# Will this change to a Trainium2 kernel pass its check?

The kernel runs 3 model parts in a row (beit, qwen317, starcoder3) on the 8 cores of one Trainium2 chip. It is written with Tile and Bass and kept as a source tree under src/, which a build step joins into one file. The check builds it, runs it in the instruction-level simulator with the race detector on, and compares the outputs with a reference. The source before the change passes.

## The change

~~~diff
--- a/src/beit/up.py
+++ b/src/beit/up.py
@@ -3,12 +3,12 @@
 from src.common import groups, stream, turn, unfold
 from src.common.core import ACTF
 from src.common.order import after
-def begin(k, n, g, w):
+def rows(k, n):
     if n >= 2:
         k.dve.wait_ge(k.s["mm"], UP_GROUP[n - 2] + 1)
-    (u, place), slot = PLACE[n], n % 2
-    at = place * 128
-    unfold.emit(k, k["fc"][:, slot], k[f"fr{u}"][:, :, at : at + 128], KT, f"x.g{u}", 16)
+    u, place = PLACE[n]
+    unfold.emit(k, k["fc"][:, n % 2], k[f"fr{u}"][:, :, place * 128 : place * 128 + 128], KT, f"x.g{u}", 16)
+def begin(k, n, g, w):
     groups.begin(k, g)
     out = groups.pair(k, g)[:, 0:HID]
     if n == 0:
@@ -25,11 +25,12 @@
     sem, _ = groups.free(g)
     after(k.act.activation(out=k["hid"][:, n % 2, :], in_=out, func=ACTF.Gelu_apprx_tanh), k.s["mm"], g + 1).then_inc(k.s[sem], 2)
 def emit(k, n, g, w):
+    rows(k, n)
     begin(k, n, g, w)
     half(k, n, g, 1)
 def turn_hidden(k, n, g, v):
     sem, value = groups.free(g)
     k.pe.wait_ge(k.s[sem], value + 2)
     turn.emit(k, v, k["hidT"][:, n % 2].rearrange("p b t -> p (b t)"), k["hid"][:, n % 2, :], KH)
-UP_GROUP = (0, 2, 4, 5, 18)
+UP_GROUP = (0, 1, 4, 6, 18)
 
--- a/src/qwen317/gate_up.py
+++ b/src/qwen317/gate_up.py
@@ -21,5 +21,5 @@
     sem, value = groups.free(g)
     k.pe.wait_ge(k.s[sem], value + 2)
     turn.emit(k, v, k["qhidT"][:, j, half * 3 : half * 3 + 3, :].rearrange("p b t -> p (b t)"), k["qhid"][:, half, :], 3)
-QKV_GROUP = (6, 9)
+QKV_GROUP = (5, 9)
 
--- a/src/timeline/beit.py
+++ b/src/timeline/beit.py
@@ -64,30 +64,30 @@
         if n == 3:
             mid.total(k, 1, 1)
     consts.table(k, ACTF.Gelu_apprx_tanh)
+    up.rows(k, 0)
+    up.begin(k, 0, 0, 0)
     mid.gather(k, 1, 1, 0)
+    up.half(k, 0, 0, 1)
 def beit_ffn(k):
-    up.emit(k, 0, 0, 0)
     mix.flip(k, 4)
     oproj.emit(k, 4)
+    up.emit(k, 1, 1, 1)
     up.turn_hidden(k, 0, 0, 10)
     mid.total(k, 2, 2)
-    down.emit(k, 0, 1, 10, 5)
-    up.emit(k, 1, 2, 1)
+    down.emit(k, 0, 2, 10, 5)
+    up.turn_hidden(k, 1, 1, 11)
     mid.mean(k, 2, 2)
-    up.turn_hidden(k, 1, 2, 11)
+    down.emit(k, 1, 3, 11, 6)
     mid.gather(k, 2, 2, 1)
-    down.emit(k, 1, 3, 11, 6)
     hand_over(k, 0, 3)
     q_in.mean(k, 0, 3)
     q_in.gather(k, 0, 3, 1)
     hand_over(k, 1, 4)
+    up.rows(k, 2)
     up.begin(k, 2, 4, 2)
     q_in.mean(k, 1, 4)
     up.half(k, 2, 4, 1)
     q_in.gather(k, 1, 4, 2)
-    up.emit(k, 3, 5, 3)
-    consts.table(k, ACTF.Exp)
-    up.turn_hidden(k, 2, 4, 12)
 def hand_over(k, j, u):
     out.total(k, j, u, True)
     q_in.stats(k, j, u)
--- a/src/timeline/qwen317.py
+++ b/src/timeline/qwen317.py
@@ -6,18 +6,21 @@
 from src.starcoder3 import ln_in as s_in
 from src.timeline.outputs import collected
 def qwen_attention(k):
-    q_qkv.matmul(k, 0, 6, 4)
-    q_qkv.rotate(k, 0, 6)
-    down.emit(k, 2, 7, 12, 7)
+    q_qkv.matmul(k, 0, 5, 3)
+    q_qkv.rotate(k, 0, 5)
+    up.emit(k, 3, 6, 4)
+    consts.table(k, ACTF.Exp)
     q_qkv.scale(k, 0)
-    up.turn_hidden(k, 3, 5, 13)
-    q_qkv.turn_rows(k, 0, 14)
-    q_scores.matmul(k, 0, 8, 14)
-    q_scores.exp(k, 0, 8)
+    up.turn_hidden(k, 2, 4, 12)
+    q_qkv.turn_rows(k, 0, 13)
+    q_scores.matmul(k, 0, 7, 13)
+    q_scores.exp(k, 0, 7)
+    down.emit(k, 2, 8, 12, 7)
+    up.turn_hidden(k, 3, 6, 14)
     out.collect(k, 0, 3)
     out.collect(k, 1, 4)
     q_qkv.matmul(k, 1, 9, 5)
-    q_mix.divide(k, 0, 8)
+    q_mix.divide(k, 0, 7)
     q_qkv.rotate(k, 1, 9)
     q_mix.emit(k, 0, 15, 10)
     q_qkv.scale(k, 1)
@@ -33,11 +36,12 @@
     q_oproj.emit(k, 1, 0, 14, 15, 10)
     q_oproj.emit(k, 1, 1, 14, 16, 11)
     mid.gather(k, 3, 5, 2)
-    down.emit(k, 3, 17, 13, 12)
+    down.emit(k, 3, 17, 14, 12)
     q_mid.total(k, 0, 6)
     q_mid.mean(k, 0, 6)
     q_mid.gather(k, 0, 6, 3)
     q_mid.total(k, 1, 7)
+    up.rows(k, 4)
     up.begin(k, 4, 18, 6)
     q_mid.mean(k, 1, 7)
     up.half(k, 4, 18, 1)
~~~

## Review

The diff reorders the beit up, down and qwen matmul groups and renumbers UP_GROUP and QKV_GROUP. This read starts with src/timeline/qwen317.py, a file of the diff: in which order do groups and turns stand on the timeline around the changed hunks?

~~~text
$ cat -n src/timeline/qwen317.py | sed -n '1,70p'
1	from src.beit import down, mid, out, up
2	from src.common import consts
3	from src.common.core import ACTF
4	from src.qwen317 import down as q_down, gate_up, mid as q_mid, mix as q_mix, oproj as q_oproj, out as q_out
5	from src.qwen317 import qkv as q_qkv, scores as q_scores
6	from src.starcoder3 import ln_in as s_in
7	from src.timeline.outputs import collected
8	def qwen_attention(k):
9	    q_qkv.matmul(k, 0, 6, 4)
10	    q_qkv.rotate(k, 0, 6)
11	    down.emit(k, 2, 7, 12, 7)
12	    q_qkv.scale(k, 0)
13	    up.turn_hidden(k, 3, 5, 13)
14	    q_qkv.turn_rows(k, 0, 14)
15	    q_scores.matmul(k, 0, 8, 14)
16	    q_scores.exp(k, 0, 8)
17	    out.collect(k, 0, 3)
18	    out.collect(k, 1, 4)
19	    q_qkv.matmul(k, 1, 9, 5)
20	    q_mix.divide(k, 0, 8)
21	    q_qkv.rotate(k, 1, 9)
22	    q_mix.emit(k, 0, 15, 10)
23	    q_qkv.scale(k, 1)
24	    q_oproj.emit(k, 0, 0, 10, 11, 8)
25	    q_qkv.turn_rows(k, 1, 16)
26	    q_scores.matmul(k, 1, 12, 16)
27	    q_scores.exp(k, 1, 12)
28	    q_oproj.emit(k, 0, 1, 10, 13, 9)
29	    mid.total(k, 3, 5)
30	    q_mix.divide(k, 1, 12)
31	    q_mix.emit(k, 1, 17, 14)
32	    mid.mean(k, 3, 5)
33	    q_oproj.emit(k, 1, 0, 14, 15, 10)
34	    q_oproj.emit(k, 1, 1, 14, 16, 11)
35	    mid.gather(k, 3, 5, 2)
36	    down.emit(k, 3, 17, 13, 12)
37	    q_mid.total(k, 0, 6)
38	    q_mid.mean(k, 0, 6)
39	    q_mid.gather(k, 0, 6, 3)
40	    q_mid.total(k, 1, 7)
41	    up.begin(k, 4, 18, 6)
42	    q_mid.mean(k, 1, 7)
43	    up.half(k, 4, 18, 1)
44	    q_mid.gather(k, 1, 7, 3)
45	    up.turn_hidden(k, 4, 18, 18)
46	    gate_up.rows(k, 0)
47	    down.emit(k, 4, 19, 18, 13)
48	    consts.table(k, ACTF.Silu)
49	def qwen_ffn(k):
50	    gate_up.emit(k, 0, 0, 20, 7)
51	    gate_up.rows(k, 1)
52	    gate_up.emit(k, 0, 1, 21, 7)
53	    gate_up.turn_hidden(k, 0, 0, 20, 19)
54	    gate_up.emit(k, 1, 0, 22, 8)
55	    gate_up.turn_hidden(k, 0, 1, 21, 20)
56	    q_down.emit(k, 0, 0, 23, 20, 14)
57	    q_down.emit(k, 0, 1, 24, 20, 15)
58	    gate_up.turn_hidden(k, 1, 0, 22, 21)
59	    for n in (2, 3):
60	        out.total(k, n, n + 6, False)
61	        out.collect(k, n, n + 6)
62	    gate_up.emit(k, 1, 1, 25, 8)
63	    q_out.total(k, 0, 10)
64	    s_in.stats(k, 0, 10)
65	    gate_up.turn_hidden(k, 1, 1, 25, 22)
66	    s_in.mean(k, 0, 10)
67	    q_down.emit(k, 1, 0, 26, 22, 16, range(0, 3))
68	    collected(k, "y0", "x.y0", 5)
69	    s_in.gather(k, 0, 10, 4)
70	    q_down.emit(k, 1, 0, 26, 22, 16, range(3, 6))
~~~

Lines 9-47 show the old order: qkv group 6, down group 7, scores 8, turn numbers 13, 14, 15, and up item 4 at group 18. The diff touches src/beit/up.py, so the next question is what begin, half and emit wait for.

~~~text
$ cat -n src/beit/up.py | sed -n '1,40p'
1	from src.beit.config import HID, KH, KT, PLACE
2	from src.beit.plan import W_UP
3	from src.common import groups, stream, turn, unfold
4	from src.common.core import ACTF
5	from src.common.order import after
6	def begin(k, n, g, w):
7	    if n >= 2:
8	        k.dve.wait_ge(k.s["mm"], UP_GROUP[n - 2] + 1)
9	    (u, place), slot = PLACE[n], n % 2
10	    at = place * 128
11	    unfold.emit(k, k["fc"][:, slot], k[f"fr{u}"][:, :, at : at + 128], KT, f"x.g{u}", 16)
12	    groups.begin(k, g)
13	    out = groups.pair(k, g)[:, 0:HID]
14	    if n == 0:
15	        k.pe.wait_ge(k.s["c.row2"], 32)
16	    groups.add_row(k, out, k["row_beit_b_up"][:])
17	    k.pe.wait_ge(k.s["uf"], w + 1)
18	    half(k, n, g, 0)
19	def half(k, n, g, part):
20	    out, slot = groups.pair(k, g)[:, 0:HID], n % 2
21	    before = (lambda kt: [stream.need(k, W_UP[kt // 4 * 2 + c]) for c in range(2)]) if n == 0 else None
22	    groups.tokens(k, [out], lambda kt: k["fc"][:, slot, kt, :], lambda kt, _: k["b_wup"][:, kt, :], KT, False, before, range(part * 4, part * 4 + 4))
23	    if part == 0:
24	        return
25	    sem, _ = groups.free(g)
26	    after(k.act.activation(out=k["hid"][:, n % 2, :], in_=out, func=ACTF.Gelu_apprx_tanh), k.s["mm"], g + 1).then_inc(k.s[sem], 2)
27	def emit(k, n, g, w):
28	    begin(k, n, g, w)
29	    half(k, n, g, 1)
30	def turn_hidden(k, n, g, v):
31	    sem, value = groups.free(g)
32	    k.pe.wait_ge(k.s[sem], value + 2)
33	    turn.emit(k, v, k["hidT"][:, n % 2].rearrange("p b t -> p (b t)"), k["hid"][:, n % 2, :], KH)
34	UP_GROUP = (0, 2, 4, 5, 18)
~~~

The diff rewrites src/timeline/beit.py around up.rows, mid.gather and beit_ffn. Question: in which order do the calls stand in that file before the change, and what stands before the first up item?

~~~text
$ cat -n src/timeline/beit.py | sed -n '36,100p'
36	    qkv.copy_out(k, 0)
37	def beit_attention(k):
38	    for head in range(2):
39	        scores.matmul(k, 0, head)
40	        scores.soft(k, 0, head)
41	    for n in range(5):
42	        if n < 4:
43	            scores.matmul(k, n + 1, 0)
44	        if n:
45	            mix.flip(k, n - 1)
46	        if n < 4:
47	            scores.soft(k, n + 1, 0)
48	        if n == 3:
49	            mid.mean(k, 0, 0)
50	        mix.turn_head(k, n, 0)
51	        if n:
52	            oproj.emit(k, n - 1)
53	        if n == 4:
54	            mid.mean(k, 1, 1)
55	        mix.turn_head(k, n, 1)
56	        if n < 4:
57	            scores.matmul(k, n + 1, 1)
58	            scores.soft(k, n + 1, 1)
59	        if n == 2:
60	            mid.total(k, 0, 0)
61	        if n == 3:
62	            mid.gather(k, 0, 0, 0)
63	        mix.emit(k, n)
64	        if n == 3:
65	            mid.total(k, 1, 1)
66	    consts.table(k, ACTF.Gelu_apprx_tanh)
67	    mid.gather(k, 1, 1, 0)
68	def beit_ffn(k):
69	    up.emit(k, 0, 0, 0)
70	    mix.flip(k, 4)
71	    oproj.emit(k, 4)
72	    up.turn_hidden(k, 0, 0, 10)
73	    mid.total(k, 2, 2)
74	    down.emit(k, 0, 1, 10, 5)
75	    up.emit(k, 1, 2, 1)
76	    mid.mean(k, 2, 2)
77	    up.turn_hidden(k, 1, 2, 11)
78	    mid.gather(k, 2, 2, 1)
79	    down.emit(k, 1, 3, 11, 6)
80	    hand_over(k, 0, 3)
81	    q_in.mean(k, 0, 3)
82	    q_in.gather(k, 0, 3, 1)
83	    hand_over(k, 1, 4)
84	    up.begin(k, 2, 4, 2)
85	    q_in.mean(k, 1, 4)
86	    up.half(k, 2, 4, 1)
87	    q_in.gather(k, 1, 4, 2)
88	    up.emit(k, 3, 5, 3)
89	    consts.table(k, ACTF.Exp)
90	    up.turn_hidden(k, 2, 4, 12)
91	def hand_over(k, j, u):
92	    out.total(k, j, u, True)
93	    q_in.stats(k, j, u)
~~~

The new calls put up at groups 0, 1, 4, 6, 18, matching the new UP_GROUP, and qkv item 0 at group 5. Open hazards: counts of uf, mm, turn and free semaphores, and other tables holding old numbers. Where are such tables and the uf semaphore in src?

~~~text
$ grep -rnE '_GROUP|"uf"|_TURN|unfold\.emit|PLACE|"fc"|"ucf"|TURNS|"qfc"' src
src/starcoder3/up.py:7:    unfold.emit(k, k[f"sc{j}"][:], k[f"sr{j}"][:], KT, f"x.s3g{j}", 16)
src/starcoder3/up.py:15:        k.pe.wait_ge(k.s["uf"], w + 1)
src/qwen317/qkv.py:8:    unfold.emit(k, k[f"qc{j}"][:], k[f"qr{j}"][:], KT, f"x.q{j}", 16)
src/qwen317/qkv.py:13:    k.pe.wait_ge(k.s["uf"], w + 1)
src/qwen317/gate_up.py:7:    k.dve.wait_ge(k.s["mm"], QKV_GROUP[j] + 1)
src/qwen317/gate_up.py:8:    unfold.emit(k, k[f"qc{j}"][:], k[f"qr{j}"][:], KT, f"x.qf{j}", 16)
src/qwen317/gate_up.py:11:    k.pe.wait_ge(k.s["uf"], w + 1)
src/qwen317/gate_up.py:24:QKV_GROUP = (6, 9)
src/common/order.py:4:SHARED = RING + ("mm", "tp", "tb", "uf", "ow.pe", "ow.dv", "ow.pl") + tuple(f"ls{n}" for n in range(PARTS)) + ("hs0", "hs1")
src/common/unfold.py:6:    after(i, k.s[recv], count).then_inc(k.s["uf"], 1)
src/beit/down.py:1:from src.beit.config import KH, PLACE
src/beit/down.py:14:    u, at = PLACE[n][0], PLACE[n][1] * 128
src/beit/config.py:8:PLACE = ((0, 0), (1, 0), (2, 0), (2, 1), (3, 0))
src/beit/plan.py:14:FFN = [("fc", (128, 2, KT, 128), BF), ("hid", (128, 2, HID), BF), ("hidT", (128, 2, KH, 128), BF)]
src/beit/up.py:1:from src.beit.config import HID, KH, KT, PLACE
src/beit/up.py:8:        k.dve.wait_ge(k.s["mm"], UP_GROUP[n - 2] + 1)
src/beit/up.py:9:    (u, place), slot = PLACE[n], n % 2
src/beit/up.py:11:    unfold.emit(k, k["fc"][:, slot], k[f"fr{u}"][:, :, at : at + 128], KT, f"x.g{u}", 16)
src/beit/up.py:17:    k.pe.wait_ge(k.s["uf"], w + 1)
src/beit/up.py:22:    groups.tokens(k, [out], lambda kt: k["fc"][:, slot, kt, :], lambda kt, _: k["b_wup"][:, kt, :], KT, False, before, range(part * 4, part * 4 + 4))
src/beit/up.py:34:UP_GROUP = (0, 2, 4, 5, 18)
src/beit/oproj.py:1:from src.beit.config import PLACE
src/beit/oproj.py:13:    u, at = PLACE[n][0], PLACE[n][1] * 128
~~~

In the old order up item 3 is unfolded as w=3 ahead of qkv item 0 at w=4, and the diff swaps them. This read of src/common/unfold.py, imported by up.py, is to show which engine unfolds, what uf counts, and what it waits for.

~~~text
$ cat -n src/common/unfold.py | sed -n '1,40p'
1	from src.common.core import CORES
2	from src.common.order import after
3	def emit(k, dst, every, blocks, recv, count):
4	    src = every.rearrange("p r (k t) -> p k r t", k=blocks)
5	    i = k.dve.tensor_copy(out=dst.rearrange("p k (r t) -> p k r t", r=CORES), in_=src)
6	    after(i, k.s[recv], count).then_inc(k.s["uf"], 1)
~~~

The group numbers of down, qkv and scores move in the diff, so src/common/groups.py, imported by up.py, decides banks and free counts. Question: which bank does group g take, and what does begin wait for?

~~~text
$ cat -n src/common/groups.py | sed -n '1,70p'
1	from src.common.order import RING
2	USED = 7
3	def pair(k, g):
4	    return k.ps[g % 3]
5	def free(g):
6	    return RING[g % 3], 2 * (USED + g // 3)
7	def begin(k, g):
8	    sem, value = free(g)
9	    k.pe.wait_ge(k.s[sem], value)
10	def tokens(k, outs, lhs, rhs, kt, first=True, before=None, steps=None):
11	    for i in steps or range(kt):
12	        if before:
13	            before(i)
14	        for n, out in enumerate(outs):
15	            last = k.pe.matmul(out, lhs(i), rhs(i, n), start=first and i == 0, stop=i == kt - 1)
16	    if i == kt - 1:
17	        last.then_inc(k.s["mm"], 1)
18	def add_row(k, out, row):
19	    k.pe.matmul(out, k["ones"][:, 0:128], row, start=True, stop=False)
~~~

Groups rotate over three ps pairs, and begin waits for the release three groups earlier; the PE waits on uf seen so far take position w+1. Open: tiles fc, hid, fr2 and their neighbours, now written or read at other times. The grep named src/beit/plan.py line 14; where do these tiles lie?

~~~text
$ cat -n src/beit/plan.py | sed -n '1,60p'
1	from src.beit.config import HEADS, HID, KH, KT, T, TILES, UNITS
2	from src.common import arena, stream
3	from src.common.core import BF, F32
4	WEIGHTS = [("b_wqkv", (128, 3, KT, 128), BF), ("b_wo", (128, 1024), BF), ("b_wup", (128, KT, HID), BF), ("b_wdn", (128, KH, 1024), BF)]
5	OWNED = [("xo", (128, TILES, 128), BF), ("xb", (128, TILES, 128), F32), ("y0", (128, TILES, 128), BF), ("bl", (128, 128), F32), ("bm", (128, 128), F32)]
6	FIRST = [
7	    ("x", (128, TILES, 1024), BF), ("xn", (128, 2, 1024), BF), ("hc", (128, TILES, KT, 128), BF), ("st12", (128, 2, 12), F32), ("mv2", (128, TILES, 2), F32),
8	    ("ve1", (128, TILES), F32), ("rs1", (128, TILES), F32), ("nm1", (128, TILES), F32), ("bcol", (128, 3), F32), ("bqs", (128, 1), F32),
9	]
10	ATTEND = [
11	    ("v", (128, TILES, 128), BF), ("qz", (128, HEADS, TILES, 128), BF), ("kT", (128, TILES, 128), BF), ("pb", (128, HEADS, 1152), BF), ("pt", (128, HEADS, T), BF),
12	    ("psum", (128, 2, HEADS), F32), ("rcp", (128, 2, HEADS), F32), ("mixn", (128, 2, 128), BF), ("mixT", (128, 2, 128), BF), ("nmax", (128, 2, HEADS), F32), ("p", (128, 2, HEADS, T), BF),
13	]
14	FFN = [("fc", (128, 2, KT, 128), BF), ("hid", (128, 2, HID), BF), ("hidT", (128, 2, KH, 128), BF)]
15	SEMS = ("c.x0", "c.x1", "c.x2", "c.x3", "c.x4", "c.xo", "c.pb", "l.dv", "l.pl", "l.act", "l.pe", "l.ev", "l.fold", "q.pe", "a.sc", "a.mx", "a.av", "a.dv", "a.t1", "a.me", "a.op", "o.pl")
16	FAR = tuple(f"x.s{n}" for n in range(4)) + tuple(f"x.g{n}" for n in range(4)) + ("x.y0",)
17	def place(k):
18	    arena.place(k, WEIGHTS, arena.WA, arena.WB)
19	    for name, at, limit in (("fr", arena.AGX, arena.RSX), ("bs", arena.RSX, arena.PART)):
20	        arena.place(k, [(f"{name}{n}", (128, 8, tiles * 128), BF) for n, (_, tiles) in enumerate(UNITS)], at, limit)
21	    arena.place(k, FIRST + ATTEND, arena.WD, arena.OWN)
22	    arena.place(k, FFN, arena.LIVE, arena.END)
23	def loads(k):
24	    i, out = k.ins, []
25	    for n, name in enumerate(("q", "k", "v")):
26	        out.append((k["b_wqkv"][:, n], i["beit_w_" + name].rearrange("(p k) n -> p k n", k=KT), None))
27	    out.append((k["b_wo"][:], i["beit_w_o"][:, :], None))
28	    up, down = i["beit_w_up"].rearrange("(k p) n -> p k n", p=128), i["beit_w_down"].rearrange("(k p) n -> p k n", p=128)
29	    return out + stream.blocks(k["b_wup"], up, KT, 4, HID) + stream.blocks(k["b_wdn"], down, KH, KH, 1024)
30	W_QKV, W_O, W_UP, W_DN = range(0, 3), 3, range(4, 8), range(8, 12)
~~~

The diff moves the unfold of up item 3, which reads fr2, behind qkv item 0, and moves the reads of group numbers. Question: where in src are the fr tiles, the mm counts and the ring written or waited on, beyond up.py?

~~~text
$ grep -rnE 'fr\{|"fr[0-9]|f"x\.g|"x\.g|s\["mm"\]|"hidT"|RING|qr\{|"qr[0-9]|def after|def need' src
src/starcoder3/up.py:22:        after(k.act.activation(out=k["shid"][:, j, n, :], in_=out, func=ACTF.Gelu_apprx_tanh), k.s["mm"], g + 1).then_inc(k.s[sem], 1)
src/qwen317/mix.py:28:    i.then_inc(k.s["mm"], 1)
src/qwen317/mix.py:30:    after(k.dve.tensor_copy(out=k["qmixT"][:, j, :], in_=ps[:, 0:256]), k.s["mm"], g + 1).then_inc(k.s[sem], 2)
src/qwen317/plan.py:22:    arena.place(k, [(f"qr{j}", (128, 8, 256), BF) for j in range(CHUNKS)], arena.AGX + 10 * arena.KIB, arena.RSX)
src/qwen317/ln_in.py:15:    exchange.gather(k, k[f"qr{j}"][:], rows, f"x.q{j}", f"hs{u % 2}")
src/qwen317/mid.py:18:    exchange.gather(k, k[f"qr{j}"][:], rows, f"x.qf{j}", f"hs{u % 2}")
src/qwen317/scores.py:14:    i.then_inc(k.s["mm"], 1)
src/qwen317/scores.py:16:    after(k.dve.tensor_reduce(out=k["qnm"][:, j, :], in_=s, axis=AX.X, op=ALU.max, negate=True), k.s["mm"], g + 1).then_inc(k.s["n.ex"], 1)
src/qwen317/qkv.py:8:    unfold.emit(k, k[f"qc{j}"][:], k[f"qr{j}"][:], KT, f"x.q{j}", 16)
src/qwen317/qkv.py:20:    after(k.act.copy(out=raw, in_=ps[:, 0:512]), k.s["mm"], g + 1).then_inc(act, 1)
src/qwen317/gate_up.py:7:    k.dve.wait_ge(k.s["mm"], QKV_GROUP[j] + 1)
src/qwen317/gate_up.py:8:    unfold.emit(k, k[f"qc{j}"][:], k[f"qr{j}"][:], KT, f"x.qf{j}", 16)
src/qwen317/gate_up.py:17:    after(k.act.activation(out=k["qsil"][:, half, :], in_=ps[:, 0:HALF], func=ACTF.Silu), k.s["mm"], g + 1).then_inc(k.s[sem], 1)
src/common/groups.py:1:from src.common.order import RING
src/common/groups.py:6:    return RING[g % 3], 2 * (USED + g // 3)
src/common/groups.py:17:        last.then_inc(k.s["mm"], 1)
src/common/stream.py:1:RING = 6
src/common/stream.py:3:    for n in [f"w{r}" for r in range(RING)] + [f"wt{h}" for h in range(3)]:
src/common/stream.py:8:        sem = k.s[f"w{load % RING}"]
src/common/stream.py:10:            k.sp.wait_ge(k.s[f"w{(load - depth) % RING}"], 16 * ((load - depth) // RING + 1))
src/common/stream.py:19:def need(k, load):
src/common/stream.py:20:    k.pe.wait_ge(k.s[f"w{load % RING}"], 16 * (load // RING + 1))
src/common/stream.py:27:def need_tail(k, h, count):
src/common/order.py:2:RING = ("r0", "r1", "r2")
src/common/order.py:4:SHARED = RING + ("mm", "tp", "tb", "uf", "ow.pe", "ow.dv", "ow.pl") + tuple(f"ls{n}" for n in range(PARTS)) + ("hs0", "hs1")
src/common/order.py:14:def after(inst, sem, value):
src/beit/down.py:11:    groups.tokens(k, [ps[:, 0:512], ps[:, 512:1024]], lambda kt: k["hidT"][:, n % 2, kt, :], lambda kt, h: k["b_wdn"][:, kt, h * 512 : h * 512 + 512], KH)
src/beit/plan.py:14:FFN = [("fc", (128, 2, KT, 128), BF), ("hid", (128, 2, HID), BF), ("hidT", (128, 2, KH, 128), BF)]
src/beit/plan.py:16:FAR = tuple(f"x.s{n}" for n in range(4)) + tuple(f"x.g{n}" for n in range(4)) + ("x.y0",)
src/beit/mid.py:39:    exchange.gather(k, k[f"fr{n}"][:], hs, f"x.g{n}", f"hs{u % 2}")
src/beit/up.py:8:        k.dve.wait_ge(k.s["mm"], UP_GROUP[n - 2] + 1)
src/beit/up.py:11:    unfold.emit(k, k["fc"][:, slot], k[f"fr{u}"][:, :, at : at + 128], KT, f"x.g{u}", 16)
src/beit/up.py:26:    after(k.act.activation(out=k["hid"][:, n % 2, :], in_=out, func=ACTF.Gelu_apprx_tanh), k.s["mm"], g + 1).then_inc(k.s[sem], 2)
src/beit/up.py:33:    turn.emit(k, v, k["hidT"][:, n % 2].rearrange("p b t -> p (b t)"), k["hid"][:, n % 2, :], KH)
src/build.py:175:    def needs(a, b, seen):  # whether loading a needs b loaded first
~~~

The plan gives fr, qr and FFN separate starts, and qr begins 10 KiB past AGX; UNITS stayed unprinted, so that overlap is open. The diff puts qkv item 0 at group 5 ahead of up item 3. Question: which engines read group 5 and free its bank in src/qwen317/qkv.py?

~~~text
$ cat -n src/qwen317/qkv.py | sed -n '1,60p'
1	from src.common import groups, stream, turn, unfold
2	from src.common.core import ACTF, ALU
3	from src.common.order import after
4	from src.qwen317.config import DH, EPS, KT, SCALE
5	from src.qwen317.plan import W_QKV
6	DV = 7
7	def matmul(k, j, g, w):
8	    unfold.emit(k, k[f"qc{j}"][:], k[f"qr{j}"][:], KT, f"x.q{j}", 16)
9	    groups.begin(k, g)
10	    if j == 0:
11	        for load in W_QKV:
12	            stream.need(k, load)
13	    k.pe.wait_ge(k.s["uf"], w + 1)
14	    groups.tokens(k, [groups.pair(k, g)[:, 0:512]], lambda kt: k[f"qc{j}"][:, kt, :], lambda kt, _: k["q_wqkv"][:, kt, :], KT)
15	def rotate(k, j, g):
16	    v, p, dv, pl, act = k.dve, k.pool, k.s["n.dv"], k.s["n.pl"], k.s["n.act"]
17	    sem, value = groups.free(g)
18	    d0, a0, ps = DV * j, 3 * j, groups.pair(k, g)
19	    raw, qa, qb = k["qraw"][:, j, :], k["qa"][:, j, :], k["qb"][:, j, :]
20	    after(k.act.copy(out=raw, in_=ps[:, 0:512]), k.s["mm"], g + 1).then_inc(act, 1)
21	    for h in range(3):
22	        i = k.act.activation(out=k["qsq"][:, h, :], in_=ps[:, h * DH : h * DH + DH], func=ACTF.Square, accum_out=k["qss"][:, j, h : h + 1])
23	        (after(i, act, a0 + 1) if h == 0 else i).then_inc(*((k.s[sem], 2) if h == 2 else (act, 1)))
24	    if j == 0:
25	        v.wait_ge(k.s["n.rot"], 18)
26	    halves = lambda t: t.rearrange("p (h s d) -> p h s d", h=3, s=2)
27	    r2 = k["rot2"][:, j, :].rearrange("p (h s d) -> p h s d", h=3, s=2)
28	    after(v.tensor_tensor(out=qa, in0=raw[:, 0:384], in1=k["rot1"][:, j, :], op=ALU.mult), act, a0 + 1).then_inc(dv, 1)
29	    for s in range(2):
30	        v.tensor_tensor(out=halves(qb)[:, :, s, :], in0=halves(raw[:, 0:384])[:, :, 1 - s, :], in1=r2[:, :, s, :], op=ALU.mult).then_inc(dv, 1)
31	    i = v.tensor_scalar(out=k["qss"][:, j, 0:3], in0=k["qss"][:, j, 0:3], scalar1=1.0 / DH, scalar2=EPS, op0=ALU.mult, op1=ALU.add)
32	    after(i, k.s[sem], value + 2).then_inc(dv, 1)
33	    after(p.tensor_tensor(out=k["qrs"][:, j, 0:3], in0=k["qss"][:, j, 0:3], in1=k["mhalf"][:, 0:3], op=ALU.pow), dv, d0 + 4).then_inc(pl, 1)
34	    after(v.tensor_tensor(out=k["qrow"][:, j, :], in0=qa, in1=qb, op=ALU.add), dv, d0 + 3).then_inc(dv, 1)
35	def scale(k, j):
36	    v, dv, d0 = k.dve, k.s["n.dv"], DV * j
37	    v.wait_ge(k.s["n.pl"], j + 1)
38	    row = k["qrow"][:, j, 256:384]
39	    after(v.tensor_scalar(out=row, in0=row, scalar1=k["qrs"][:, j, 2:3], scalar2=None, op0=ALU.mult), dv, d0 + 5).then_inc(dv, 1)
40	    v.tensor_scalar(out=k["qsc"][:, j, :], in0=k["qrs"][:, j, 0:2], scalar1=SCALE, scalar2=None, op0=ALU.mult).then_inc(dv, 1)
41	def turn_rows(k, j, v):
42	    k.pe.wait_ge(k.s["n.dv"], DV * j + 6)
43	    turn.emit(k, v, k["qkT"][:, j].rearrange("p h t -> p (h t)"), k["qrow"][:, j, :], 3)
~~~

up.py line 33 calls turn.emit for the hidden rows; the diff keeps turn 12 for up item 2, moves up item 3 from 13 to 14 and the rows of qkv item 0 from 14 to 13. Question: which engines increment tp and tb in src/common/turn.py, and do waits there name a turn number?

~~~text
$ cat -n src/common/turn.py | sed -n '1,40p'
1	from src.common import arena
2	from src.common.order import after
3	def transposes(k, v, src, blocks):
4	    k.pe.wait_ge(k.s["tb"], v)
5	    out = arena.turn_bank(k, blocks * 128)
6	    for b in range(blocks):
7	        i = k.pe.transpose(out[:, b * 128 : b * 128 + 128], src[:, b * 128 : b * 128 + 128], k["ident"][:])
8	    i.then_inc(k.s["tp"], 1)
9	def copy_out(k, v, dst, blocks, act=False):
10	    out = arena.turn_bank(k, blocks * 128)
11	    i = k.act.copy(out=dst, in_=out) if act else k.dve.tensor_copy(out=dst, in_=out)
12	    after(i, k.s["tp"], v + 1).then_inc(k.s["tb"], 1)
13	def emit(k, v, dst, src, blocks):
14	    transposes(k, v, src, blocks)
15	    copy_out(k, v, dst, blocks)
~~~

The diff moves down item 0 to group 2, item 2 to group 8, and gives item 3 turn 14. Question: what does src/beit/down.py wait for before reading hidT?

~~~text
$ cat -n src/beit/down.py | sed -n '1,40p'
1	from src.beit.config import KH, PLACE
2	from src.beit.plan import W_DN
3	from src.common import groups, parts, stream
4	def emit(k, n, g, v, q):
5	    if n == 0:
6	        for load in W_DN:
7	            stream.need(k, load)
8	    groups.begin(k, g)
9	    k.pe.wait_ge(k.s["tb"], v + 1)
10	    ps = groups.pair(k, g)
11	    groups.tokens(k, [ps[:, 0:512], ps[:, 512:1024]], lambda kt: k["hidT"][:, n % 2, kt, :], lambda kt, h: k["b_wdn"][:, kt, h * 512 : h * 512 + 512], KH)
12	    sem, value = groups.free(g)
13	    parts.pack(k, ps, ("mm", g + 1), sem, q)
14	    u, at = PLACE[n][0], PLACE[n][1] * 128
15	    parts.send(k, (sem, value + 2), q, k[f"bs{u}"][:, :, at : at + 128], f"x.s{u}")
~~~

Turns use one bank: each waits tb at v, and in turn.emit DVE copies; rotate frees group 5 at its last ACT read, and the new turns 10 to 15 stay ordered. Open: LIVE's neighbours, UNITS sizes, and PE work in mid.gather. Where do bounds, UNITS, LIVE users and transposing modules stand in src?

~~~text
$ grep -rnE '\b(LIVE|AGX|WD)\b|^(UNITS|HID|KH|KT|END)\b|\bEND\b|turn\.(transposes|emit)|transposes\(|k\.pe\.(transpose|matmul)\(' src
src/starcoder3/config.py:3:KT, KH = 24, 6
src/starcoder3/plan.py:7:    arena.place(k, [("s_wup", (128, KT, HID), BF)], arena.WB, arena.WD)
src/starcoder3/plan.py:8:    arena.place(k, [("s_wdn", (128, 6, 3072), BF)], arena.WD, arena.OWN)
src/starcoder3/plan.py:9:    arena.place(k, [(f"sr{j}", (128, 8, 384), BF) for j in range(CHUNKS)], arena.AGX, arena.RSX)
src/starcoder3/plan.py:11:    arena.place(k, [(f"sc{j}", (128, KT, 128), BF) for j in range(CHUNKS)], arena.LIVE, arena.LIVE + 12 * arena.KIB)
src/starcoder3/plan.py:12:    arena.place(k, [("y2g" + n, (128, 1024), BF) for n in THIRDS], arena.LIVE, arena.LIVE + 12 * arena.KIB)
src/starcoder3/up.py:26:    turn.emit(k, v, k["qhidT"][:, j, half * 3 : half * 3 + 3, :].rearrange("p b t -> p (b t)"), k["shid"][:, j, half, :], 3)
src/starcoder3/out.py:11:        i = k.pe.matmul(arena.own_bank(k, 0, 128), k["ident"][:], k[f"ss{j}"][:, r, c], start=r == 0, stop=r == CORES - 1)
src/qwen317/config.py:3:KT, KH = 16, 6
src/qwen317/plan.py:15:    arena.place(k, ATTEND, arena.WC, arena.WD)
src/qwen317/plan.py:17:    arena.place(k, [("q_wg", (128, KT, HID), BF), ("q_wu", (128, KT, HID), BF)], arena.WD, arena.OWN)
src/qwen317/plan.py:19:    at = arena.place(k, FFN, arena.LIVE + 8 * arena.KIB, arena.END)
src/qwen317/plan.py:20:    arena.place(k, [("qsil", (128, 2, HALF), BF)], at, arena.END)
src/qwen317/plan.py:22:    arena.place(k, [(f"qr{j}", (128, 8, 256), BF) for j in range(CHUNKS)], arena.AGX + 10 * arena.KIB, arena.RSX)
src/qwen317/qkv.py:43:    turn.emit(k, v, k["qkT"][:, j].rearrange("p h t -> p (h t)"), k["qrow"][:, j, :], 3)
src/qwen317/gate_up.py:23:    turn.emit(k, v, k["qhidT"][:, j, half * 3 : half * 3 + 3, :].rearrange("p b t -> p (b t)"), k["qhid"][:, half, :], 3)
src/common/turn.py:3:def transposes(k, v, src, blocks):
src/common/turn.py:7:        i = k.pe.transpose(out[:, b * 128 : b * 128 + 128], src[:, b * 128 : b * 128 + 128], k["ident"][:])
src/common/turn.py:14:    transposes(k, v, src, blocks)
src/common/arena.py:8:WD = WC + 12 * KIB
src/common/arena.py:9:OWN = WD + 48 * KIB
src/common/arena.py:10:AGX = OWN + 15 * KIB
src/common/arena.py:11:RSX = AGX + 18 * KIB
src/common/arena.py:13:LIVE = PART + 10 * KIB
src/common/arena.py:14:END = CONST + 207 * KIB + 512
src/common/arena.py:35:    return nc.sbuf_tensor("arena", [128, END - CONST], mybir.dt.uint8)
src/common/groups.py:15:            last = k.pe.matmul(out, lhs(i), rhs(i, n), start=first and i == 0, stop=i == kt - 1)
src/common/groups.py:19:    k.pe.matmul(out, k["ones"][:, 0:128], row, start=True, stop=False)
src/common/consts.py:30:        k.pe.matmul(out, k["warm"][:, 0:128], k["warm"][:], start=True, stop=True, skip_group_check=True)
src/common/norms.py:13:        i = k.pe.matmul(arena.own_bank(k, 0, w), k["ident"][:], slots[:, r, :], start=r == 0, stop=r == CORES - 1)
src/common/norms.py:32:    k.pe.matmul(ps, k["mean8"][:], k["ms"][:, 0 : 2 * n], start=True, stop=True).then_inc(k.s["ow.pe"], 1)
src/common/norms.py:61:    k.pe.matmul(ps, k["mean8"][:], k["ms"][:, 0:1], start=True, stop=True).then_inc(k.s["ow.pe"], 1)
src/common/norms.py:75:        i = k.pe.transpose(arena.own_rows(k, h * 128, h * 128 + 128), k["rows"][:, h * 128 : h * 128 + 128], k["ident"][:])
src/beit/mix.py:8:    turn.transposes(k, 2 * n + head, k["p"][:, n % 2, head, :], TILES)
src/beit/mix.py:28:    k.pe.transpose(out, k["mixn"][:, n % 2, :], k["ident"][:]).then_inc(k.s["a.t1"], 1)
src/beit/config.py:3:KT, KH = 8, 4
src/beit/config.py:7:UNITS = ((3, 1), (4, 1), (0, 2), (2, 1))
src/beit/plan.py:19:    for name, at, limit in (("fr", arena.AGX, arena.RSX), ("bs", arena.RSX, arena.PART)):
src/beit/plan.py:21:    arena.place(k, FIRST + ATTEND, arena.WD, arena.OWN)
src/beit/plan.py:22:    arena.place(k, FFN, arena.LIVE, arena.END)
(45 lines in all)
~~~

The list put FFN at LIVE and fr at AGX, with UNITS of 1, 1, 2, 1 tiles, and norms.py shows PE work in an own bank; 5 of 45 lines were cut off. mid.gather and the weight-load guards stay unread. Question: does the changed kernel pass?

## Verdict

1. The change brings up item 1 forward, puts qkv item 0 before up item 3, delays down item 2, splits up item 0 around mid.gather, and renumbers groups and turns.
2. fc: before, up.py:7-8 with UP_GROUP guarded the rewrite. The new (0, 1, 4, 6, 18) matches the new calls, so DVE still waits for the slot's last reader. QKV_GROUP 5 likewise protects qc0 (gate_up.py:7).
3. uf: unfold.py:5-6 increments it from DVE in program order. Ups 0, 1, 2 take w 0-2, qkv 0 takes 3, up 3 takes 4, qkv 1 takes 5, up 4 takes 6. Closed.
4. Banks: groups.py:3-9 waits three groups back. Group 8 waits for group 5, freed after its last Square (qkv.py:20-23). up.py:26 frees 4 and 6. Closed.
5. Turns: turn.py:4 and 12 serialize one bank; 10 to 15 are emitted in order. down.py:9 names 12 and 14 correctly. hidT slots are rewritten after PE passed down 0 and 1. Closed.
6. Memory: fr2 is read later, but fr takes 10 KiB (five tiles of 2 KiB), and qr starts at AGX + 10 KiB (qwen317/plan.py:22). Closed against qr.
7. Open: PE work inside mid.gather between the halves of up 0, and guards of weight loads. The heaviest risk is a blocked queue; producers of the waits read are emitted earlier, so it likely does not fire.

Forecast: passes.

## The check

~~~text
tile_stack_beit_qwen317_starcoder3.py: 48 modules, 1342 lines
Relative error of output 0 in the simulator: 3.385e-03
Relative error of output 1 in the simulator: 4.868e-03
Relative error of output 2 in the simulator: 5.447e-03
1 passed
~~~

## What the pass rests on

The changed kernel passed, with relative errors 3.385e-03, 4.868e-03 and 5.447e-03. The swap of qkv item 0 and up item 3 shifts their uf positions: up.py:17 still has to wait for the item's own unfold copy. Question: what does the check say when up item 3 waits for uf at 4 instead of 5?

The fourth argument 4 of up.emit for item 3 makes PE wait for uf at 5, the DVE copy from fr2 into fc slot 1. With 3 the wait is met by the copy of qc0, which group 5 already awaited. With 3, nothing read orders that copy against the matmuls of group 6. They should read fc slot 1 while or before DVE rewrites it, likely a race on fc.

~~~diff
--- a/src/timeline/qwen317.py
+++ b/src/timeline/qwen317.py
@@ -8,7 +8,7 @@
 def qwen_attention(k):
     q_qkv.matmul(k, 0, 5, 3)
     q_qkv.rotate(k, 0, 5)
-    up.emit(k, 3, 6, 4)
+    up.emit(k, 3, 6, 3)
     consts.table(k, ACTF.Exp)
     q_qkv.scale(k, 0)
     up.turn_hidden(k, 2, 4, 12)
~~~

The build should succeed; the simulator's race detector then likely stops with RaceCondition between the DVE copy into fc slot 1 and a PE matmul of group 6 that reads it.

~~~text
tile_stack_beit_qwen317_starcoder3.py: 48 modules, 1342 lines
E   concourse.bass_interp.WorkerRaceCondition: Worker process crashed during simulation: 1 (exit code 1), 2 (exit code 1), 3 (exit code 1), 4 (exit code 1), 5 (exit code 1), 6 (exit code 1), 7 (exit code 1), 8 (exit code 1)
E   Worker 1 raised bass_rust.RaceCondition: Single-core race (core 0)
E   WRITE(timed_kernel/fc_168) without proper synchronization with prior op READ(timed_kernel/fc_168) which is PE instruction #476, but this WRITE is only synchronized with PE instructions through #474.
E   Prior Instruction I-1361 :  PE Matmult wait:S[uf]>=4 out=[dt.float32@pair0_set:[[1024, 128], [1, 512]]] in=[dt.bfloat16@timed_kernel/b_wup_137_set:[[4096, 128], [1, 512]], dt.bfloat16@timed_kernel/fc_168_set+1024:[[2048, 128], [1, 128]]] start_tensor_calc=False stop_tensor_calc=False tile_size=(128, 128) tile_position=(0, 0)  layer=timed_kernel
E   Current Instruction I-1357 : DVE TensorCopy wait:S[x_g2]>=16 out=[dt.bfloat16@timed_kernel/fc_168_set+1024:[[2048, 128], [1, 1024]]] in=[dt.bfloat16@timed_kernel/fr2_141_set+128:[[2048, 128], [16, 8], [256, 8], [1, 16]]]  update:S[uf]++1 layer=timed_kernel
E   Prior READ AP: PhysicalAccessPattern(ap=[[2048, 128], [1, 128]], offset=1024, dtype=dt.bfloat16, dynamic_ap_info=None, memref='timed_kernel/fc_168', memsetref='timed_kernel/fc_168_set', shape_register=None, bass_ap=None)
E   Current WRITE AP: PhysicalAccessPattern(ap=[[2048, 128], [1, 1024]], offset=1024, dtype=dt.bfloat16, dynamic_ap_info=None, memref='timed_kernel/fc_168', memsetref='timed_kernel/fc_168_set', shape_register=None, bass_ap=None)
E   Shadow view of prior READ:625
E   Shadow view of current WRITE:624
E   Prior Instruction Traceback:
E     File "test_sim_stack_beit_qwen317_starcoder3.py", line 1161, in test_tile_stack_beit_qwen317_starcoder3
E       _rtest()
E     File "test_sim_stack_beit_qwen317_starcoder3.py", line 867, in test_tile_stack_beit_qwen317_starcoder3
E       _ret = tile_stack_beit_qwen317_starcoder3_kernel(tc, ins, outs)
E     File "src/main.py:12, in tile_stack_beit_qwen317_starcoder3_kernel
E       schedule__run(common_core__Core(tc, ins, outs))
E     File "src/schedule.py:15, in schedule__run
E       schedule__body(k)
E     File "src/schedule.py:40, in schedule__body
E       timeline_qwen317__qwen_attention(k)
E     File "src/timeline/qwen317.py:11, in timeline_qwen317__qwen_attention
E       beit_up__emit(k, 3, 6, 3)
E     File "src/beit/up.py:29, in beit_up__emit
E       beit_up__begin(k, n, g, w)
E     File "src/beit/up.py:18, in beit_up__begin
E       beit_up__half(k, n, g, 0)
E     File "src/beit/up.py:22, in beit_up__half
E       common_groups__tokens(k, [out], lambda kt: k["fc"][:, slot, kt, :], lambda kt, _: k["b_wup"][:, kt, :], beit_config__KT, False, before, range(part * 4, part * 4 + 4))
E     File "src/common/groups.py:15, in common_groups__tokens
E       last = k.pe.matmul(out, lhs(i), rhs(i, n), start=first and i == 0, stop=i == kt - 1)
E   Current Instruction Traceback:
E     File "test_sim_stack_beit_qwen317_starcoder3.py", line 1161, in test_tile_stack_beit_qwen317_starcoder3
E       _rtest()
E     File "test_sim_stack_beit_qwen317_starcoder3.py", line 867, in test_tile_stack_beit_qwen317_starcoder3
E       _ret = tile_stack_beit_qwen317_starcoder3_kernel(tc, ins, outs)
E     File "src/main.py:12, in tile_stack_beit_qwen317_starcoder3_kernel
E       schedule__run(common_core__Core(tc, ins, outs))
E     File "src/schedule.py:15, in schedule__run
E       schedule__body(k)
E     File "src/schedule.py:40, in schedule__body
...
E     File "src/common/unfold.py:5, in common_unfold__emit
E       i = k.dve.tensor_copy(out=dst.rearrange("p k (r t) -> p k r t", r=common_core__CORES), in_=src)
E   caused by RuntimeError: in instruction I-1357: OpDebugInfo(OpDebugInfoData { op_name: None, tensorizer_id: None, filename: Some("tile_stack_beit_qwen317_starcoder3.py"), lineno: Some(756), bass_funcname: Some("common_unfold__emit"), kernel_name: Some("test_tile_stack_beit_qwen317_starcoder3:timed_kernel"), 
E   (The other workers' errors are in this exception's `raised`, and on stderr.)
1 failed
~~~

## Why

The change emits qkv item 0 before up item 3, and the uf numbers follow. unfold.py:6 adds one to uf for each unfold copy on DVE. qkv item 0 now passes 3 and up item 3 passes 4, so up.py:17 makes PE wait for uf at 5 before group 6 reads fc slot 1. The changed kernel passed. With 3 in place of 4, the race detector reported RaceCondition: a PE Matmult waiting for uf at 4 read fc, unordered with the DVE TensorCopy from fr2 into it. This isolates that wait alone; the new UP_GROUP, QKV_GROUP, group and turn numbers were not broken separately.

In these versions, the uf wait of up item 3 held when its value counted that item's own copy (4 before the change, 5 after), and failed one copy short.

Read before the verdict: src/timeline/qwen317.py:1-70, src/beit/up.py:1-40, src/timeline/beit.py:36-100, src/common/unfold.py:1-40, src/common/groups.py:1-70, src/beit/plan.py:1-60, src/qwen317/qkv.py:1-60, src/common/turn.py:1-40, src/beit/down.py:1-40.
